# Will this change to a Trainium2 kernel pass its check?

The kernel runs 3 model parts in a row (beit, qwen317, starcoder3) on the 8 cores of one Trainium2 chip. It is written with Tile and Bass and kept as a source tree under src/, which a build step joins into one file. The check builds it, runs it in the instruction-level simulator with the race detector on, and compares the outputs with a reference. The source before the change passes.

## The change

~~~diff
--- a/src/beit/attn.py
+++ b/src/beit/attn.py
@@ -2,7 +2,7 @@
 from src.beit.config import ORDER, TILES
 from src.common import clock, exchange, stream
 from src.common.kit import ACT, FREE, MAX
-UNITS = 2 * TILES
+UNITS, DEPTH = 2 * TILES, 3
 SEMS = ("a_s", "a_max", "a_exp", "a_rec", "a_pt", "a_pd", "a_pa", "a_av", "a_mix", "a_sent")
 REMOTE = ("a_in",)
 def emptied(s, u):
@@ -10,41 +10,43 @@
 def pe(k):
     nc, s, p, pT, v = k.nc.tensor, k.sem, k.sb("b_p"), k.sb("b_pT"), k.sb("b_v")
     clock.spin(k, 3, 6)
-    nc.wait_ge(s["l_qe"], 2 * TILES)
+    nc.wait_ge(s["l_z"], 2)
+    nc.wait_ge(s["l_qe"], 3 * TILES)
     nc.wait_ge(s["l_ve"], TILES)
     stream.landed(k, nc, load.TOEP)
-    scores(k, 0)
-    scores(k, 1)
+    for u in range(DEPTH):
+        scores(k, u)
     for u in range(UNITS):
-        r = u % 2
         nc.wait_ge(s["a_exp"], u + 1)
-        if u >= 2:
-            nc.wait_ge(*emptied(s, u - 2))
-        t = k.bank_bf(4 + r)
+        if u:
+            nc.wait_ge(*emptied(s, u - 1))
         for c in range(TILES):
-            tr = nc.transpose(t[:, c * 128 : (c + 1) * 128], p[:, r, c * 128 : (c + 1) * 128], k.sb("ident")[:])
+            tr = nc.transpose(k.bank_bf(6)[:, c * 128 : (c + 1) * 128], p[:, u % DEPTH, c * 128 : (c + 1) * 128], k.sb("ident")[:])
         tr.then_inc(s["a_pt"], 1)
-        if u + 2 < UNITS:
-            scores(k, u + 2)
+        if u + DEPTH < UNITS:
+            scores(k, u + DEPTH)
         nc.wait_ge(*emptied(s, u))
-        if u >= 2:
-            nc.wait_ge(s["a_mix"], u - 1)
+        if u:
+            nc.wait_ge(s["a_mix"], u)
+        head = u % 2 * 64
         for c in range(TILES):
-            mm = nc.matmul(k.bank(6 + r)[:, 0:64], pT[:, r, c * 128 : (c + 1) * 128], v[:, c, r * 64 : r * 64 + 64], start=c == 0, stop=c == TILES - 1)
+            mm = nc.matmul(k.bank(7)[:, 0:64], pT[:, u % 2, c * 128 : (c + 1) * 128], v[:, c, head : head + 64], start=c == 0, stop=c == TILES - 1)
         mm.then_inc(s["a_av"], 1)
 def scores(k, u):
-    nc, i, r = k.nc.tensor, ORDER[u // 2], u % 2
-    ps, at, u0 = k.bank(2 * r, 2), slice(r * 64, r * 64 + 64), 512 - 128 * i
+    nc, i, head = k.nc.tensor, ORDER[u // 2], u % 2
+    ps, u0 = banks(k, u), 512 - 128 * i
     for lo, hi in ((0, 512), (512, 640)):
-        nc.matmul(ps[:, lo:hi], k.sb("flip")[:], k.sb("b_toep")[:, r, u0 + lo : u0 + hi], start=True, stop=False)
-        mm = nc.matmul(ps[:, lo:hi], k.sb("b_qT")[at, i * 128 : (i + 1) * 128], k.sb("b_kT")[at, lo:hi], start=False, stop=True)
+        nc.matmul(ps[:, lo:hi], k.sb("flip")[:], k.sb("b_toep")[:, head, u0 + lo : u0 + hi], start=True, stop=False)
+        mm = nc.matmul(ps[:, lo:hi], k.sb("b_qT")[:, head, i * 128 : (i + 1) * 128], k.sb("b_kT")[:, lo:hi], start=False, stop=True)
     mm.then_inc(k.sem["a_s"], 1)
+def banks(k, u):
+    return k.bank(2 * (u % DEPTH), 2)
 def dve(k):
     nc, s = k.nc.vector, k.sem
     for u in range(UNITS + 1):
         if u < UNITS:
             nc.wait_ge(s["a_s"], u + 1)
-            nc.tensor_reduce(k.sb("b_nmax")[:, u : u + 1], k.bank(2 * (u % 2), 2)[:, 0:640], axis=FREE, op=MAX, negate=True).then_inc(s["a_max"], 1)
+            nc.tensor_reduce(k.sb("b_nmax")[:, u : u + 1], banks(k, u)[:, 0:640], axis=FREE, op=MAX, negate=True).then_inc(s["a_max"], 1)
         if u >= 1:
             n = u - 1
             nc.wait_ge(s["a_exp"], n + 1)
@@ -53,26 +55,26 @@
                 nc.wait_ge(s["a_pt"], n + 1)
                 if n >= 2:
                     nc.wait_ge(s["a_av"], n - 1)
-                nc.tensor_copy(k.sb("b_pT")[:, n % 2, :], k.bank_bf(4 + n % 2)[:, 0:640]).then_inc(s["a_pd"], 1)
+                nc.tensor_copy(k.sb("b_pT")[:, n % 2, :], k.bank_bf(6)[:, 0:640]).then_inc(s["a_pd"], 1)
 def act(k):
     nc, s = k.nc.scalar, k.sem
     for u in range(UNITS + 2):
         if u < UNITS:
             nc.wait_ge(s["a_max"], u + 1)
-            if u >= 2:
-                nc.wait_ge(s["a_pt"], u - 1)
-            nc.activation(k.sb("b_p")[:, u % 2, :], k.bank(2 * (u % 2), 2)[:, 0:640], ACT.Exp, bias=k.sb("b_nmax")[:, u : u + 1],
+            if u >= DEPTH:
+                nc.wait_ge(s["a_pt"], u - DEPTH + 1)
+            nc.activation(k.sb("b_p")[:, u % DEPTH, :], banks(k, u)[:, 0:640], ACT.Exp, bias=k.sb("b_nmax")[:, u : u + 1],
                           accum_out=k.sb("b_sum")[:, u : u + 1]).then_inc(s["a_exp"], 1)
         if 1 <= u <= UNITS and u % 4 == 0:
             n = u - 1
             nc.wait_ge(s["a_pt"], n + 1)
             nc.wait_ge(s["a_av"], n - 1)
-            nc.activation(k.sb("b_pT")[:, 1, :], k.bank_bf(5)[:, 0:640], ACT.Copy).then_inc(s["a_pa"], 1)
+            nc.activation(k.sb("b_pT")[:, 1, :], k.bank_bf(6)[:, 0:640], ACT.Copy).then_inc(s["a_pa"], 1)
         if u >= 2:
             n = u - 2
             nc.wait_ge(s["a_av"], n + 1)
             nc.wait_ge(s["a_rec"], n + 1)
-            nc.activation(k.sb("b_mix")[:, n // 2, n % 2 * 64 : n % 2 * 64 + 64], k.bank(6 + n % 2)[:, 0:64], ACT.Copy,
+            nc.activation(k.sb("b_mix")[:, n // 2, n % 2 * 64 : n % 2 * 64 + 64], k.bank(7)[:, 0:64], ACT.Copy,
                           scale=k.sb("b_rec")[:, n : n + 1]).then_inc(s["a_mix"], 1)
 def pool(k):
     for a in range(TILES):
--- a/src/beit/fold.py
+++ b/src/beit/fold.py
@@ -1,6 +1,6 @@
 from src.beit import load
 from src.beit.config import FT
-from src.common import stream
+from src.common import consts, stream
 from src.common.consts import VECS, column
 from src.common.kit import ACT, ADD, F32, MUL
 SEMS = ("w_pool", "w_act", "w_b", "w_d")
@@ -10,38 +10,40 @@
         stream.landed(k, engine, load.WQKV + m)
 def scale_pool(k):
     nc, s = k.nc.gpsimd, k.sem
-    nc.wait_ge(s["c_d"], VECS[0])
+    nc.wait_ge(s["w_d"], 1)
     ready(k, nc)
     for j in range(FT):
         if j not in ON_ACT:
-            nc.tensor_scalar(k.sb("b_wf")[:, j, :], k.sb("b_wqkv")[:, j, :], column(k, "beit_g_a", j), 0.0, MUL, ADD).then_inc(s["w_pool"], 1)
+            nc.tensor_scalar(k.sb("b_wf")[:, :, j, :], k.sb("b_wqkv")[:, :, j, :], k.sb("b_g32")[:, j : j + 1], 0.0, MUL, ADD).then_inc(s["w_pool"], 1)
 def scale_act(k):
     nc, s = k.nc.scalar, k.sem
-    nc.wait_ge(s["c_d"], VECS[0])
+    nc.wait_ge(s["w_d"], 1)
     ready(k, nc)
     for j in ON_ACT:
-        nc.activation(k.sb("b_wf")[:, j, :], k.sb("b_wqkv")[:, j, :], ACT.Copy, scale=column(k, "beit_g_a", j)).then_inc(s["w_act"], 1)
+        nc.activation(k.sb("b_wf")[:, :, j, :], k.sb("b_wqkv")[:, :, j, :], ACT.Copy, scale=k.sb("b_g32")[:, j : j + 1]).then_inc(s["w_act"], 1)
 def bias_pe(k):
-    nc, s, w, b = k.nc.tensor, k.sem, k.sb("b_wqkv"), k.sb("b_bab")
+    nc, s, w, b = k.nc.tensor, k.sem, k.sb("b_wqkv"), k.sb("b_gb")[:, 1, :]
     nc.wait_ge(s["w_d"], 1)
     ready(k, nc)
     for n in range(2):
         for j in range(FT):
-            mm = nc.matmul(k.bank(3)[:, n : n + 1], w[:, j, n * 128 : (n + 1) * 128], b[:, j : j + 1], start=j == 0, stop=j == FT - 1)
+            mm = nc.matmul(k.bank(3)[:, n : n + 1], w[:, n, j, :], b[:, j : j + 1], start=j == 0, stop=j == FT - 1)
     mm.then_inc(s["w_b"], 1)
     for j in range(FT):
-        mm = nc.matmul(k.bank(3)[0:1, 128:256], b[:, j : j + 1], w[:, j, 256:384], start=j == 0, stop=j == FT - 1)
+        mm = nc.matmul(k.bank(3)[0:1, 128:256], b[:, j : j + 1], w[:, 2, j, :], start=j == 0, stop=j == FT - 1)
     mm.then_inc(s["w_b"], 1)
     nc.wait_ge(s["w_d"], 4)
     nc.matmul(k.bank(2)[:, 0:128], k.sb("b_one")[0:1, :], k.sb("b_vrow")[0:1, :], start=True, stop=True).then_inc(s["w_b"], 1)
 def first_dve(k):
     nc, s = k.nc.vector, k.sem
-    nc.wait_ge(s["c_d"], VECS[0])
-    nc.tensor_copy(k.sb("b_bab")[:], column(k, "beit_b_a", 0, 8)).then_inc(s["w_d"], 1)
+    nc.wait_ge(s["b_ga"], 32)
     nc.memset(k.sb("b_one")[0:1, :], 1.0)
+    nc.tensor_copy(k.sb("b_g32")[:], k.sb("b_gb")[:, 0, :]).then_inc(s["w_d"], 1)
 def bias_dve(k):
     nc, s = k.nc.vector, k.sem
     nc.wait_ge(s["w_b"], 2)
+    consts.vecs_dve(k, 0)
+    nc.wait_ge(s["c_d"], VECS[0])
     nc.tensor_scalar(k.sb("b_q8")[:], k.bank(3)[:, 0:1], column(k, "beit_b_q", 0), 0.125, ADD, MUL).then_inc(s["w_d"], 1)
     nc.tensor_scalar(k.sb("b_kb")[:], k.bank(3)[:, 1:2], column(k, "beit_b_k", 0), 0.0, ADD, ADD).then_inc(s["w_d"], 1)
     nc.tensor_copy(k.sb("b_vrow")[0:1, :], k.bank(3)[0:1, 128:256]).then_inc(s["w_d"], 1)
--- a/src/beit/ln1.py
+++ b/src/beit/ln1.py
@@ -3,7 +3,7 @@
 from src.common import clock, consts, stream
 from src.common.counts import ROOT_LN1, STAT_LN1
 from src.common.kit import ACT, ADD, MUL, SUB
-SEMS = ("l_st", "l_hn", "l_tr", "l_ev", "l_qk", "l_v", "l_qe", "l_ve")
+SEMS = ("l_z", "l_st", "l_hn", "l_tr", "l_ev", "l_qk", "l_v", "l_qe", "l_ve")
 def dve(k):
     nc, s = k.nc.vector, k.sem
     x, h, bn, mv, rs = k.sb("b_x"), k.sb("b_h"), k.sb("b_bn"), k.sb("b_mv"), k.sb("b_rs")
@@ -21,7 +21,6 @@
             nc.wait_ge(s["flip"], ROOT_LN1 + n + 1)
             nc.tensor_scalar(h[:, n, :], x[:, n, :], mv[:, n, 0:1], rs[:, n : n + 1], SUB, MUL).then_inc(s["l_hn"], 1)
         if i == 0:
-            consts.vecs_dve(k, 0)
             fold.first_dve(k)
         if i == 1:
             fold.bias_dve(k)
@@ -36,6 +35,10 @@
             if n == 0:
                 nc.wait_ge(s["w_d"], 5)
             nc.tensor_tensor(k.sb("b_v")[:, n, :], k.bank(6 + n % 2)[:, 0:128], k.sb("b_bvb")[:], ADD).then_inc(s["l_ve"], 1)
+def zeros_dve(k):
+    for head in range(2):
+        other = slice(64 - head * 64, 128 - head * 64)
+        k.nc.vector.memset(k.sb("b_qT")[other, head, :], 0.0).then_inc(k.sem["l_z"], 1)
 def act(k):
     nc, s, hT = k.nc.scalar, k.sem, k.sb("b_hT")
     for i in range(TILES + 3):
@@ -54,7 +57,9 @@
             nc.wait_ge(s["l_qk"], 2 * n + 2)
             if n == 0:
                 nc.wait_ge(s["w_d"], 3)
-            nc.activation(k.sb("b_qT")[:, at], ps[:, 0:128], ACT.Identity, bias=k.sb("b_q8")[:], scale=0.125).then_inc(s["l_qe"], 1)
+            for head in range(2):
+                own = slice(head * 64, head * 64 + 64)
+                nc.activation(k.sb("b_qT")[own, head, at], ps[own, 0:128], ACT.Identity, bias=k.sb("b_q8")[own], scale=0.125).then_inc(s["l_qe"], 1)
             nc.activation(k.sb("b_kT")[:, at], ps[:, 128:256], ACT.Identity, bias=k.sb("b_kb")[:]).then_inc(s["l_qe"], 1)
 def pe(k):
     nc, s, h, hT, w = k.nc.tensor, k.sem, k.sb("b_h"), k.sb("b_hT"), k.sb("b_wf")
@@ -64,7 +69,7 @@
             if i >= 2:
                 nc.wait_ge(s["l_ev"], i - 1)
             for j in range(FT):
-                t = nc.transpose(k.bank_bf(i % 2)[:, j * 128 : (j + 1) * 128], h[:, i, j * 128 : (j + 1) * 128], k.sb("ident")[:])
+                t = nc.transpose(k.bank_bf(i % 2)[:, j * 128 : (j + 1) * 128], h[:, i, j::FT], k.sb("ident")[:])
             t.then_inc(s["l_tr"], 1)
         if i == 0:
             fold.bias_pe(k)
@@ -81,12 +86,12 @@
                 nc.wait_ge(s["w_act"], len(fold.ON_ACT))
             nc.wait_ge(s["l_ev"], n + 1)
             if n >= 2:
-                nc.wait_ge(s["l_qe"], 2 * (n - 1))
+                nc.wait_ge(s["l_qe"], 3 * (n - 1))
                 nc.wait_ge(s["l_ve"], n - 1)
             at = slice(n * 128, (n + 1) * 128)
             for m in range(3):
                 for j in range(FT):
-                    wj, hj = w[:, j, m * 128 : (m + 1) * 128], hT[:, j, at]
+                    wj, hj = w[:, m, j, :], hT[:, j, at]
                     out = k.bank(6 + n % 2)[:, 0:128] if m == 2 else k.bank(4 + n % 2)[:, m * 128 : (m + 1) * 128]
                     mm = nc.matmul(out, hj if m == 2 else wj, wj if m == 2 else hj, start=j == 0, stop=j == FT - 1)
                 mm.then_inc(s["l_v" if m == 2 else "l_qk"], 1)
--- a/src/beit/load.py
+++ b/src/beit/load.py
@@ -4,11 +4,11 @@
 from src.common.kit import ADD, MUL
 WQKV, BV, SMALL, TOEP, WO, WUP, WDOWN, END = 2, 8, 9, 16, 17, 19, 20, 21
 X = (0, 1, 5, 6, 7)
-SEMS = ("b_pre",)
+SEMS = ("b_pre", "b_ga")
 def loads(k, pid):
     x, wq = k.ins["beit_x"], k.sb("b_wqkv")
     tiles = [(k.sb("b_x")[:, i, :], x[i * 128 : (i + 1) * 128, :], None) for i in range(TILES)]
-    weights = [(wq[:, :, n * 128 : (n + 1) * 128], rows(k, f"beit_w_{name}"), None) for n, name in enumerate(("q", "k", "v"))]
+    weights = [(wq[:, n, :, :], by_eight(k.ins[f"beit_w_{name}"][:, :]), None) for n, name in enumerate(("q", "k", "v"))]
     out = tiles[:2] + weights + tiles[2:]
     out.append((k.sb("b_bv")[:], k.ins["beit_b_v"][:].partition_broadcast(128), None))
     out += [(k.sb(name)[:], k.ins[src][:].partition_broadcast(80), None) for name, src in (("b_bo", "beit_b_o"), ("b_lsa", "beit_ls_a"))]
@@ -20,9 +20,14 @@
     wo = rows(k, "beit_w_o")
     out += [(k.sb("b_wo")[:, j : j + 4, :], wo[:, j : j + 4, :], None) for j in (0, 4)]
     out.append((k.sb("b_wup")[:], rows(k, "beit_w_up"), None))
-    out.append((k.sb("b_wdown")[:], rows(k, "beit_w_down"), (("l_qe", 2 * TILES), ("l_ve", TILES))))
+    out.append((k.sb("b_wdown")[:], rows(k, "beit_w_down"), (("l_qe", 3 * TILES), ("l_ve", TILES))))
     assert len(out) == END
     return out
+def by_eight(w):
+    return w.rearrange("(p j) c -> p j c", j=8)
+def gains(k, engine):
+    for n, name in enumerate(("beit_g_a", "beit_b_a")):
+        engine.dma_start(out=k.sb("b_gb")[:, n, :], in_=k.ins[name][:].rearrange("(p j) -> p j", j=8)).then_inc(k.sem["b_ga"], 16)
 def rows(k, name):
     return k.ins[name][:, :].rearrange("(j p) c -> p j c", p=128)
 def small_dve(k):
--- a/src/beit/plan.py
+++ b/src/beit/plan.py
@@ -2,15 +2,16 @@
 from src.common.kit import BF, F32
 from src.common.layout import ACTS, TAIL, W1
 def plan():
-    weights, _ = stack(W1, ("b_toep", (128, 2, 1152), BF), ("b_wqkv", (128, 8, 384), BF), ("b_wo", (128, 8, 1024), BF),
+    weights, _ = stack(W1, ("b_toep", (128, 2, 1152), BF), ("b_wqkv", (128, 3, 8, 128), BF), ("b_wo", (128, 8, 1024), BF),
                        ("b_wup", (128, 8, 512), BF), ("b_wdown", (128, 4, 1024), BF))
-    folded, _ = stack(W1 + 35_328, ("b_wf", (128, 8, 384), BF), ("b_bvb", (128, 128), F32), ("b_vrow", (1, 128), F32), ("b_one", (1, 128), F32), ("b_bab", (128, 8), BF),
+    folded, _ = stack(W1 + 35_328, ("b_wf", (128, 3, 8, 128), BF), ("b_bvb", (128, 128), F32), ("b_vrow", (1, 128), F32), ("b_one", (1, 128), F32),
                       ("b_kb", (128, 1), F32))
-    packs, _ = stack(ACTS + 40_960, ("vec_rows0", (128, 128), BF), ("vec_rows1", (128, 128), BF), ("vec_rows2", (128, 128), BF))
+    weights2, _ = stack(ACTS + 40_960, ("b_p", (128, 3, 640), BF))
+    packs, _ = stack(ACTS + 55_296, ("vec_rows0", (128, 128), BF), ("vec_rows1", (128, 128), BF), ("vec_rows2", (128, 128), BF))
     first, _ = stack(ACTS, ("b_x", (128, 5, 1024), BF), ("b_hT", (128, 8, 640), BF))
-    attn, end = stack(ACTS + 20_480, ("b_qT", (128, 640), BF), ("b_kT", (128, 640), BF), ("b_v", (128, 5, 128), BF),
-                      ("b_p", (128, 2, 640), BF), ("b_pT", (128, 2, 640), BF), ("b_mix", (128, 5, 128), BF))
-    assert end == ACTS + 30_720
+    attn, end = stack(ACTS + 20_480, ("b_qT", (128, 2, 640), BF), ("b_kT", (128, 640), BF), ("b_v", (128, 5, 128), BF),
+                      ("b_pT", (128, 2, 640), BF), ("b_mix", (128, 5, 128), BF), ("b_gb", (128, 2, 8), BF), ("b_g32", (128, 8), F32))
+    assert end <= ACTS + 30_720
     ring, _ = stack(ACTS + 30_720, ("b_h", (128, 5, 1024), BF))
     mlp, _ = stack(ACTS, ("b_h2T_all", (128, 8, 8, 80), BF), ("b_recv", (128, 5, 1024), BF), ("b_part", (128, 5, 1024), BF),
                    ("b_hidT", (128, 4, 640), BF), ("b_h2", (80, 1024), BF), ("b_h2T", (128, 8, 80), BF))
@@ -21,5 +22,5 @@
                       ("b_bdl", (128, 8), F32), ("b_lsmT", (128, 8), F32), ("b_xbT", (128, 5, 8, 16), F32), ("b_y0T", (128, 5, 128), BF),
                       ("b_ytmp", (128, 2, 8, 16), F32), ("b_ysq", (128, 2, 128), BF), ("b_y0", (128, 5, 128), BF))
     assert end <= TAIL, end - ACTS
-    return weights + packs + folded + first + attn + ring + mlp + keep
+    return weights + weights2 + packs + folded + first + attn + ring + mlp + keep
 
--- a/src/common/consts.py
+++ b/src/common/consts.py
@@ -1,7 +1,7 @@
 from concourse import mybir
 from src.common.kit import ADD, BF, F32, FREE
 PACKS = (
-    (("beit_g_a", 8), ("beit_b_a", 8), ("beit_b_q", 1), ("beit_b_k", 1)),
+    (("beit_b_q", 1), ("beit_b_k", 1)),
     (("beit_g_m", 8), ("beit_b_m", 8), ("beit_b_up", 4), ("beit_b_down", 8), ("beit_ls_m", 8)),
     (("qwen317_g_a", 16), ("qwen317_g_m", 16), ("starcoder3_g_m", 24), ("starcoder3_b_m", 24), ("starcoder3_b_up", 6)),
 )
--- a/src/qwen/load.py
+++ b/src/qwen/load.py
@@ -7,16 +7,17 @@
 END = WDOWN + 6
 SEMS = ("q_small_in",)
 def loads(k):
-    mixed, normed, handed, joined = (("a_in", 80),), (("h_in3", 16),), (("y_in1", 16),), (("h2_in0", 16),)
+    mixed, normed, handed = (("a_in", 80),), (("h_in3", 16),), (("y_in1", 16),)
+    gate_up = (mixed, normed, normed, normed, handed, handed)
     out = []
     for name, lo, n in (("q", 0, 256), ("k", 256, 128), ("v", 384, 128)):
         out.append((k.sb("q_wqkv")[:, :, lo : lo + n], rows(k, f"qwen317_w_{name}"), None))
     out.append((k.sb("q_wo")[:], rows(k, "qwen317_w_o"), mixed))
     for c in range(3):
         for n, name in enumerate(("gate", "up")):
-            out.append((k.sb("q_wgu")[:, c, n, :, :], rows(k, f"qwen317_w_{name}")[:, :, c * 256 : (c + 1) * 256], handed if c else normed))
+            out.append((k.sb("q_wgu")[:, c, n, :, :], rows(k, f"qwen317_w_{name}")[:, :, c * 256 : (c + 1) * 256], gate_up[2 * c + n]))
     down = rows(k, "qwen317_w_down")
-    out += [(k.sb("q_wdown")[:, m, :], down[:, m, :], joined) for m in range(6)]
+    out += [(k.sb("q_wdown")[:, m, :], down[:, m, :], handed) for m in range(6)]
     assert len(out) == END - WQKV
     return out
 def small_sp(k):
--- a/src/schedule.py
+++ b/src/schedule.py
@@ -56,26 +56,27 @@
     for a in (0, 1):
         for u in range(3 * a, 3 * a + 3):
             q_mlp.up_pe(k, u)
+            if u == 3:
+                s_norm.sum_pe(k, 0)
             if u == 4:
-                s_norm.sum_pe(k, 0)
-        if a:
-            s_norm.total_pe(k, 0)
+                s_norm.total_pe(k, 0)
         mlp.down_pe(k, Q, a)
     s_norm.rows_pe(k, 0)
     for a in (0, 1):
         for u in range(3 * a, 3 * a + 3):
             s_mlp.up_pe(k, u)
+            if u == 1:
+                s_norm.sum_pe(k, 1)
             if u == 2:
-                s_norm.sum_pe(k, 1)
+                s_norm.total_pe(k, 1)
             if u == 4:
                 s_mlp.sum_pe(k, 0)
-        if a == 0:
-            s_norm.total_pe(k, 1)
         mlp.down_pe(k, S, a)
         if a == 0:
             s_norm.rows_pe(k, 1)
     s_mlp.sum_pe(k, 1)
 def act(k):
+    b_load.gains(k, k.nc.scalar)
     consts.loads(k, k.nc.scalar, 0)
     b_ln1.act(k)
     b_attn.act(k)
@@ -110,17 +111,19 @@
     for u in (0, 1, 2):
         q_mlp.up_act(k, u)
     mlp.down_act(k, Q, 0)
-    for u in (3, 4):
-        q_mlp.up_act(k, u)
+    q_mlp.up_act(k, 3)
     s_norm.out_act(k, 0)
+    q_mlp.up_act(k, 4)
+    s_norm.root_act(k, 0)
+    k.warm("Silu", 6)
     q_mlp.up_act(k, 5)
-    s_norm.root_act(k, 0)
     mlp.down_act(k, Q, 1)
     s_norm.rows_act(k, 0)
     k.warm("Gelu_apprx_tanh", 4)
-    for u in (0, 1, 2):
+    for u in (0, 1):
         s_mlp.up_act(k, u)
     s_norm.out_act(k, 1)
+    s_mlp.up_act(k, 2)
     s_norm.root_act(k, 1)
     k.warm("Gelu_apprx_tanh", 5)
     mlp.down_act(k, S, 0)
@@ -130,6 +133,7 @@
     mlp.down_act(k, S, 1)
 def dve(k):
     consts.dve(k)
+    b_ln1.zeros_dve(k)
     b_ln1.dve(k)
     consts.dve_late(k)
     b_load.small_dve(k)
@@ -166,11 +170,11 @@
         q_mlp.up_dve(k, u)
     mlp.down_dve(k, Q, 0)
     q_mlp.up_dve(k, 3)
+    s_norm.out_dve(k, 0)
     q_mlp.up_dve(k, 4)
-    s_norm.out_dve(k, 0)
-    q_mlp.up_dve(k, 5)
     s_norm.moments_dve(k, 0)
     s_norm.norm_dve(k, 0)
+    q_mlp.up_dve(k, 5)
     mlp.down_dve(k, Q, 1)
     s_norm.out_dve(k, 1)
     s_norm.moments_dve(k, 1)
--- a/src/star/load.py
+++ b/src/star/load.py
@@ -16,7 +16,7 @@
         out.append((k.sb("s_bd")[:, n, :], bias[n].unsqueeze(1).to_broadcast([8, 16, 128]), None))
     down = rows(k, "starcoder3_w_down")
     for m in range(2 * CHUNKS):
-        out.append((k.sb("s_wdown")[:, m, :], down[:, m, :], (("m_u", 4 + m // 2),)))
+        out.append((k.sb("s_wdown")[:, m, :], down[:, m, :], (("m_u", 4), ("p_in0", 16)) if m < 2 else (("m_u", 6), ("h3_in0", 16))))
     assert len(out) == END - WUP
     return out
 
~~~

## Review

The diff empties pack 0 in src/common/consts.py of beit_g_a and beit_b_a and moves the call of consts.vecs_dve(k, 0) into fold.bias_dve. This read opens src/common/consts.py, named in the diff, to ask how packs are loaded, who increments c_d, which bank vecs uses, and what VECS[0] counts.

~~~text
$ cat -n src/common/consts.py | sed -n '1,80p'
1	from concourse import mybir
2	from src.common.kit import ADD, BF, F32, FREE
3	PACKS = (
4	    (("beit_g_a", 8), ("beit_b_a", 8), ("beit_b_q", 1), ("beit_b_k", 1)),
5	    (("beit_g_m", 8), ("beit_b_m", 8), ("beit_b_up", 4), ("beit_b_down", 8), ("beit_ls_m", 8)),
6	    (("qwen317_g_a", 16), ("qwen317_g_m", 16), ("starcoder3_g_m", 24), ("starcoder3_b_m", 24), ("starcoder3_b_up", 6)),
7	)
8	WIDTH = tuple(sum(n for _, n in pack) for pack in PACKS)
9	SEMS = ("c_pool", "c_d", "c_v0", "c_v1", "c_v2", "c_p")
10	VECS = (7, 8, 9)
11	PLACE = ((7, 0), (2, 0), (2, 64))
12	MASKED = -1e30
13	def rows():
14	    return [("ident", (128, 128), BF), ("flip", (128, 128), BF), ("pick", (128, 16), BF), ("spread", (128, 240), BF), ("ident32", (128, 128), F32), ("ones", (128, 128), BF),
15	            *((f"vecs{p}", (128, w), F32) for p, w in enumerate(WIDTH)),
16	            ("mask", (128, 128), BF), ("warm", (128, 8), F32), ("ones32", (128, 1), F32), ("twos32", (128, 1), F32), ("eps6", (128, 1), F32), ("eps5", (128, 1), F32)]
17	def column(k, name, j, n=1):
18	    for p, pack in enumerate(PACKS):
19	        at = 0
20	        for other, count in pack:
21	            if other == name:
22	                return k.sb(f"vecs{p}")[:, at + j : at + j + n]
23	            at += count
24	    raise KeyError(name)
25	def loads(k, engine, p):
26	    at = 0
27	    for name, n in PACKS[p]:
28	        src = k.ins[name][:].rearrange("(j f) -> j f", f=128)
29	        engine.dma_start(out=k.sb(f"vec_rows{p}")[at : at + n, :], in_=src).then_inc(k.sem[f"c_v{p}"], 16)
30	        at += n
31	def pool(k):
32	    nc, s = k.nc.gpsimd, k.sem["c_pool"]
33	    for name in ("ident", "flip", "mask"):
34	        nc.memset(k.sb(name)[:], 0.0).then_inc(s, 1)
35	    differ, least = mybir.AluOpType.not_equal, mybir.AluOpType.is_ge
36	    for n, (name, step, base, op, fill) in enumerate((("ident", -1, 0, differ, 1.0), ("flip", 1, -127, differ, 1.0), ("mask", -1, 0, least, MASKED))):
37	        t = k.sb(name)[:]
38	        nc.wait_ge(s, n + 1)
39	        nc.affine_select(out=t, in_=t, pattern=[[step, 128]], compare_op=op, fill=fill, base=base, channel_multiplier=1).then_inc(s, 1)
40	def dve(k):
41	    nc, s = k.nc.vector, k.sem
42	    for name, value in (("eps6", 1e-6), ("eps5", 1e-5), ("ones", 1.0), ("ones32", 1.0), ("twos32", 2.0), ("spread", 0.0)):
43	        nc.memset(k.sb(name)[:], value).then_inc(s["c_d"], 1)
44	def turned(k, p):
45	    return k.bank_bf(PLACE[p][0])[:, PLACE[p][1] : PLACE[p][1] + WIDTH[p]]
46	def vecs_dve(k, p):
47	    k.nc.vector.wait_ge(k.sem["c_p"], 3 if p else 1)
48	    k.nc.vector.tensor_copy(k.sb(f"vecs{p}")[:], turned(k, p)).then_inc(k.sem["c_d"], 1)
49	def dve_late(k):
50	    nc, s, ident = k.nc.vector, k.sem, k.sb("ident")
51	    nc.wait_ge(s["c_pool"], 4)
52	    nc.tensor_copy(k.sb("ident32")[:], ident[:]).then_inc(s["c_d"], 1)
53	    with k.nc.allow_low_precision("sums of zeros and one 1 are exact"):
54	        nc.tensor_reduce(k.sb("pick")[:], ident[:].rearrange("p (r q) -> p q r", q=16), axis=FREE, op=ADD).then_inc(s["c_d"], 1)
55	    nc.wait_ge(s["c_d"], 11)
56	    nc.tensor_copy(k.sb("spread")[:, 112:128], k.sb("pick")[:]).then_inc(s["c_d"], 1)
57	def pe(k, p):
58	    nc, s, n = k.nc.tensor, k.sem, WIDTH[p]
59	    nc.wait_ge(s["c_pool"], 4)
60	    nc.wait_ge(s[f"c_v{p}"], 16 * len(PACKS[p]))
61	    nc.transpose(turned(k, p), k.sb(f"vec_rows{p}")[0:n, :], k.sb("ident")[0:n, 0:n]).then_inc(s["c_p"], 1)
~~~

Lines 11, 40-48 and 57-61 show pack 0 turned into bank 7 at column 0, c_v0 awaited at 16 per name, c_p raised by the transpose, c_d reaching 7 after six memsets and the copy of pack 0 at line 48. The diff moves that copy into fold.bias_dve, called by src/beit/ln1.py. This read asks which instructions in ln1 write bank 7 and how they stand to that copy.

~~~text
$ cat -n src/beit/ln1.py | sed -n '1,80p'
1	from src.beit import fold, load
2	from src.beit.config import FT, TILES
3	from src.common import clock, consts, stream
4	from src.common.counts import ROOT_LN1, STAT_LN1
5	from src.common.kit import ACT, ADD, MUL, SUB
6	SEMS = ("l_st", "l_hn", "l_tr", "l_ev", "l_qk", "l_v", "l_qe", "l_ve")
7	def dve(k):
8	    nc, s = k.nc.vector, k.sem
9	    x, h, bn, mv, rs = k.sb("b_x"), k.sb("b_h"), k.sb("b_bn"), k.sb("b_mv"), k.sb("b_rs")
10	    for i in range(TILES + 4):
11	        if i < TILES:
12	            stream.landed(k, nc, load.X[i])
13	            for c in range(2):
14	                nc.bn_stats(out=bn[:, i, c, :], in_=x[:, i, c * 512 : (c + 1) * 512]).then_inc(s["l_st"], 1)
15	            nc.wait_ge(s["l_st"], 2 * i + 2)
16	            nc.bn_aggr(out=mv[:, i, :], in_=bn[:, i, :, :]).then_inc(s["stat"], 1)
17	        if 1 <= i <= TILES:
18	            n = i - 1
19	            nc.wait_ge(s["root"], ROOT_LN1 + n + 1)
20	            nc.reciprocal(rs[:, n : n + 1], rs[:, n : n + 1]).then_inc(s["flip"], 1)
21	            nc.wait_ge(s["flip"], ROOT_LN1 + n + 1)
22	            nc.tensor_scalar(h[:, n, :], x[:, n, :], mv[:, n, 0:1], rs[:, n : n + 1], SUB, MUL).then_inc(s["l_hn"], 1)
23	        if i == 0:
24	            consts.vecs_dve(k, 0)
25	            fold.first_dve(k)
26	        if i == 1:
27	            fold.bias_dve(k)
28	        if i == 2:
29	            fold.value_dve(k)
30	        if i == TILES + 3:
31	            consts.vecs_dve(k, 1)
32	            consts.vecs_dve(k, 2)
33	        if i >= 4:
34	            n = i - 4
35	            nc.wait_ge(s["l_v"], n + 1)
36	            if n == 0:
37	                nc.wait_ge(s["w_d"], 5)
38	            nc.tensor_tensor(k.sb("b_v")[:, n, :], k.bank(6 + n % 2)[:, 0:128], k.sb("b_bvb")[:], ADD).then_inc(s["l_ve"], 1)
39	def act(k):
40	    nc, s, hT = k.nc.scalar, k.sem, k.sb("b_hT")
41	    for i in range(TILES + 3):
42	        if i < TILES:
43	            nc.wait_ge(s["stat"], STAT_LN1 + i + 1)
44	            nc.activation(k.sb("b_rs")[:, i : i + 1], k.sb("b_mv")[:, i, 1:2], ACT.Sqrt, bias=k.sb("eps6")[:]).then_inc(s["root"], 1)
45	        if i == 1:
46	            fold.scale_act(k)
47	        if 2 <= i <= TILES + 1:
48	            n = i - 2
49	            nc.wait_ge(s["l_tr"], n + 1)
50	            nc.activation(hT[:, :, n * 128 : (n + 1) * 128], k.bank_bf(n % 2).rearrange("p (j t) -> p j t", j=FT), ACT.Copy).then_inc(s["l_ev"], 1)
51	        if i >= 3:
52	            n = i - 3
53	            ps, at = k.bank(4 + n % 2), slice(n * 128, (n + 1) * 128)
54	            nc.wait_ge(s["l_qk"], 2 * n + 2)
55	            if n == 0:
56	                nc.wait_ge(s["w_d"], 3)
57	            nc.activation(k.sb("b_qT")[:, at], ps[:, 0:128], ACT.Identity, bias=k.sb("b_q8")[:], scale=0.125).then_inc(s["l_qe"], 1)
58	            nc.activation(k.sb("b_kT")[:, at], ps[:, 128:256], ACT.Identity, bias=k.sb("b_kb")[:]).then_inc(s["l_qe"], 1)
59	def pe(k):
60	    nc, s, h, hT, w = k.nc.tensor, k.sem, k.sb("b_h"), k.sb("b_hT"), k.sb("b_wf")
61	    for i in range(TILES + 1):
62	        if i < TILES:
63	            nc.wait_ge(s["l_hn"], i + 1)
64	            if i >= 2:
65	                nc.wait_ge(s["l_ev"], i - 1)
66	            for j in range(FT):
67	                t = nc.transpose(k.bank_bf(i % 2)[:, j * 128 : (j + 1) * 128], h[:, i, j * 128 : (j + 1) * 128], k.sb("ident")[:])
68	            t.then_inc(s["l_tr"], 1)
69	        if i == 0:
70	            fold.bias_pe(k)
71	            clock.spin(k, 7, 4)
72	        if i == TILES:
73	            nc.wait_ge(s["w_d"], 5)
74	            consts.pe(k, 1)
75	            consts.pe(k, 2)
76	            clock.spin(k, 3, 4)
77	        if i >= 1:
78	            n = i - 1
79	            if n == 0:
80	                nc.wait_ge(s["w_pool"], FT - len(fold.ON_ACT))
~~~

Bank 7 is written at line 71 and read at line 38 for odd n: the spin follows fold.bias_pe, whose wait for w_d 4 is met only after the moved copy on the DVE, so that side looks closed; where pack 0 is turned stays open. Hazards: memory moved in plan.py, early loads, l_qe readers, moved norm steps. Which tiles lie over b_p and the moved packs?

~~~text
$ cat -n src/beit/plan.py | sed -n '1,26p'
1	from src.common.arena import stack
2	from src.common.kit import BF, F32
3	from src.common.layout import ACTS, TAIL, W1
4	def plan():
5	    weights, _ = stack(W1, ("b_toep", (128, 2, 1152), BF), ("b_wqkv", (128, 8, 384), BF), ("b_wo", (128, 8, 1024), BF),
6	                       ("b_wup", (128, 8, 512), BF), ("b_wdown", (128, 4, 1024), BF))
7	    folded, _ = stack(W1 + 35_328, ("b_wf", (128, 8, 384), BF), ("b_bvb", (128, 128), F32), ("b_vrow", (1, 128), F32), ("b_one", (1, 128), F32), ("b_bab", (128, 8), BF),
8	                      ("b_kb", (128, 1), F32))
9	    packs, _ = stack(ACTS + 40_960, ("vec_rows0", (128, 128), BF), ("vec_rows1", (128, 128), BF), ("vec_rows2", (128, 128), BF))
10	    first, _ = stack(ACTS, ("b_x", (128, 5, 1024), BF), ("b_hT", (128, 8, 640), BF))
11	    attn, end = stack(ACTS + 20_480, ("b_qT", (128, 640), BF), ("b_kT", (128, 640), BF), ("b_v", (128, 5, 128), BF),
12	                      ("b_p", (128, 2, 640), BF), ("b_pT", (128, 2, 640), BF), ("b_mix", (128, 5, 128), BF))
13	    assert end == ACTS + 30_720
14	    ring, _ = stack(ACTS + 30_720, ("b_h", (128, 5, 1024), BF))
15	    mlp, _ = stack(ACTS, ("b_h2T_all", (128, 8, 8, 80), BF), ("b_recv", (128, 5, 1024), BF), ("b_part", (128, 5, 1024), BF),
16	                   ("b_hidT", (128, 4, 640), BF), ("b_h2", (80, 1024), BF), ("b_h2T", (128, 8, 80), BF))
17	    keep, end = stack(ACTS + 40_960, ("b_x1", (80, 1024), F32), ("b_xb", (80, 1024), F32), ("b_bo", (80, 1024), BF),
18	                      ("b_lsa", (80, 1024), BF), ("b_mixo", (80, 1024), BF), ("b_mixT", (128, 8, 80), BF), ("b_bv", (128, 128), BF),
19	                      ("b_xown", (80, 1024), BF), ("b_bn", (128, 5, 2, 6), F32), ("b_mv", (128, 5, 2), F32), ("b_rs", (128, 5), F32),
20	                      ("b_nmax", (128, 10), F32), ("b_sum", (128, 10), F32), ("b_rec", (128, 10), F32), ("b_q8", (128, 1), F32),
21	                      ("b_bdl", (128, 8), F32), ("b_lsmT", (128, 8), F32), ("b_xbT", (128, 5, 8, 16), F32), ("b_y0T", (128, 5, 128), BF),
22	                      ("b_ytmp", (128, 2, 8, 16), F32), ("b_ysq", (128, 2, 128), BF), ("b_y0", (128, 5, 128), BF))
23	    assert end <= TAIL, end - ACTS
24	    return weights + packs + folded + first + attn + ring + mlp + keep
~~~

Lines 14-22 put b_x1, 4096 bytes, at ACTS + 40_960 and b_mixT, 1280 bytes, at ACTS + 55_296, after b_x1, b_xb, b_bo, b_lsa and b_mixo. So b_p would lie inside b_x1 in partitions 0-79 and the packs inside b_mixT. Who touches b_x1, b_mixT, a removed name, l_qe or the changed gates over all of src/?

~~~text
$ grep -rnE 'b_x1"|b_mixT|b_bab|beit_[gb]_a"|vec_rows|l_qe|"m_u"|a_in\b|h_in3|h_in\{|y_in1|h2_in0|p_in0|h3_in0|::[A-Z]' src
src/qwen/mlp.py:23:    mm.then_inc(s["m_u"], 1)
src/qwen/mlp.py:26:    nc.wait_ge(s["m_u"], u + 1)
src/qwen/load.py:10:    mixed, normed, handed, joined = (("a_in", 80),), (("h_in3", 16),), (("y_in1", 16),), (("h2_in0", 16),)
src/qwen/oproj.py:8:REMOTE = ("o_in0", "o_in1", "h2_in0", "h2_in1")
src/common/mlp.py:4:SEMS = ("m_u", "m_s", "m_h", "m_d", "m_ed", "m_ea", "p_sent")
src/common/mlp.py:5:REMOTE = ("p_in0", "p_in1", "p_in2", "p_in3")
src/common/consts.py:4:    (("beit_g_a", 8), ("beit_b_a", 8), ("beit_b_q", 1), ("beit_b_k", 1)),
src/common/consts.py:29:        engine.dma_start(out=k.sb(f"vec_rows{p}")[at : at + n, :], in_=src).then_inc(k.sem[f"c_v{p}"], 16)
src/common/consts.py:61:    nc.transpose(turned(k, p), k.sb(f"vec_rows{p}")[0:n, :], k.sb("ident")[0:n, 0:n]).then_inc(s["c_p"], 1)
src/beit/tail.py:7:REMOTE = ("y_in0", "y_in1", "ss_in0", "ss_in1", "y0_in0", "y0_in1")
src/beit/mlp.py:15:        nc.wait_ge(s[f"h_in{p}"], exchange.LANDED)
src/beit/attn.py:7:REMOTE = ("a_in",)
src/beit/attn.py:13:    nc.wait_ge(s["l_qe"], 2 * TILES)
src/beit/attn.py:80:        exchange.scatter(k, k.sb("b_mixo")[a * 16 : (a + 1) * 16, :], k.sb("b_mix")[:, a, :], "R (S q) f -> S q (R f)", "a_in", "a_sent")
src/beit/plan.py:7:    folded, _ = stack(W1 + 35_328, ("b_wf", (128, 8, 384), BF), ("b_bvb", (128, 128), F32), ("b_vrow", (1, 128), F32), ("b_one", (1, 128), F32), ("b_bab", (128, 8), BF),
src/beit/plan.py:9:    packs, _ = stack(ACTS + 40_960, ("vec_rows0", (128, 128), BF), ("vec_rows1", (128, 128), BF), ("vec_rows2", (128, 128), BF))
src/beit/plan.py:17:    keep, end = stack(ACTS + 40_960, ("b_x1", (80, 1024), F32), ("b_xb", (80, 1024), F32), ("b_bo", (80, 1024), BF),
src/beit/plan.py:18:                      ("b_lsa", (80, 1024), BF), ("b_mixo", (80, 1024), BF), ("b_mixT", (128, 8, 80), BF), ("b_bv", (128, 128), BF),
src/beit/fold.py:17:            nc.tensor_scalar(k.sb("b_wf")[:, j, :], k.sb("b_wqkv")[:, j, :], column(k, "beit_g_a", j), 0.0, MUL, ADD).then_inc(s["w_pool"], 1)
src/beit/fold.py:23:        nc.activation(k.sb("b_wf")[:, j, :], k.sb("b_wqkv")[:, j, :], ACT.Copy, scale=column(k, "beit_g_a", j)).then_inc(s["w_act"], 1)
src/beit/fold.py:25:    nc, s, w, b = k.nc.tensor, k.sem, k.sb("b_wqkv"), k.sb("b_bab")
src/beit/fold.py:40:    nc.tensor_copy(k.sb("b_bab")[:], column(k, "beit_b_a", 0, 8)).then_inc(s["w_d"], 1)
src/beit/load.py:23:    out.append((k.sb("b_wdown")[:], rows(k, "beit_w_down"), (("l_qe", 2 * TILES), ("l_ve", TILES))))
src/beit/ln1.py:6:SEMS = ("l_st", "l_hn", "l_tr", "l_ev", "l_qk", "l_v", "l_qe", "l_ve")
src/beit/ln1.py:57:            nc.activation(k.sb("b_qT")[:, at], ps[:, 0:128], ACT.Identity, bias=k.sb("b_q8")[:], scale=0.125).then_inc(s["l_qe"], 1)
src/beit/ln1.py:58:            nc.activation(k.sb("b_kT")[:, at], ps[:, 128:256], ACT.Identity, bias=k.sb("b_kb")[:]).then_inc(s["l_qe"], 1)
src/beit/ln1.py:84:                nc.wait_ge(s["l_qe"], 2 * (n - 1))
src/beit/oproj.py:9:REMOTE = ("h_in0", "h_in1", "h_in2", "h_in3")
src/beit/oproj.py:14:    nc.wait_ge(s["a_in"], exchange.LANDED * TILES)
src/beit/oproj.py:22:            mm = nc.matmul(k.bank(2 + n)[0:OWN, :], k.sb("b_mixT")[:, j, :], k.sb("b_wo")[:, j, n * 512 : (n + 1) * 512], start=j == 0, stop=j == FT - 1)
src/beit/oproj.py:27:        t = nc.transpose(k.bank(6 + j // HALF)[:, j % HALF * OWN : (j % HALF + 1) * OWN], k.sb("b_x1")[:, j * 128 : (j + 1) * 128], k.sb("ident32")[0:OWN, 0:OWN])
src/beit/oproj.py:46:    nc, s, x1, xb = k.nc.vector, k.sem, k.sb("b_x1"), k.sb("b_xb")
src/beit/oproj.py:49:    nc.tensor_copy(k.sb("b_mixT")[:, 0:HALF, :], k.bank_bf(0)[:, 0 : HALF * OWN].rearrange("p (j t) -> p j t", t=OWN)).then_inc(s["o_d"], 1)
src/beit/oproj.py:79:    nc.activation(k.sb("b_mixT")[:, HALF:FT, :], k.bank_bf(1)[:, 0 : HALF * OWN].rearrange("p (j t) -> p j t", t=OWN), ACT.Copy).then_inc(s["o_a"], 1)
src/beit/oproj.py:83:    nc.activation(k.sb("b_h2")[:, 512:1024], k.sb("b_x1")[:, 512:1024], ACT.Identity, bias=k.sb("b_rs")[0:OWN, 1:2], scale=k.sb("b_rs")[0:OWN, 0:1]).then_inc(s["o_a"], 1)
src/beit/oproj.py:93:        exchange.spread(k, k.sb("b_h2T_all")[:, :, at, :], k.sb("b_h2T")[:, at, :], "R p j t -> S p R j t", f"h_in{p}", "h_sent")
src/star/norm.py:7:REMOTE = ("h3_in0", "h3_in1", "y1_in")
src/star/mlp.py:25:    mm.then_inc(s["m_u"], 1)
src/star/mlp.py:29:    nc.wait_ge(s["m_u"], n + 1)
src/star/load.py:19:        out.append((k.sb("s_wdown")[:, m, :], down[:, m, :], (("m_u", 4 + m // 2),)))
~~~

In b_x1 the DVE, PE and ACT of src/beit/oproj.py appear (lines 46, 27, 83); b_mixT is written at lines 49 and 79; l_qe sits in ln1, attn pe and the b_wdown gate, each edited. The diff also loosens gates in src/qwen/load.py. Where do W1, q_wgu and q_wdown lie in memory?

~~~text
$ grep -rnE 'stack\(|^(W1|W2|ACTS|TAIL|CONST|[A-Z0-9_, ]+) = .*[0-9]_[0-9]{3}|\("q_w|"s_wup|"s_wdown"|LANDED =|CHUNKS =|UNITS =|y_in1|OWN =' src
src/qwen/mlp.py:21:            w = k.sb("q_wgu")[:, c, n // 2, j, n % 2 * 128 : n % 2 * 128 + 128]
src/qwen/plan.py:6:    weights, end = stack(W2, ("q_wqkv", (128, 16, 512), BF), ("q_wo", (128, 2, 2048), BF), ("q_wgu", (128, 3, 2, 16, 256), BF), ("q_wdown", (128, 6, 2048), BF))
src/qwen/plan.py:8:    early, end = stack(TAIL, ("q_ss", (16, 2), F32), ("q_ss_all", (128, 2), F32), ("q_cs", (128, 2, 2, 64), BF), ("q_gn", (128, 2, 128), BF))
src/qwen/plan.py:9:    attn, end = stack(W1, ("q_tab", (128, 2, 4, 3, 64), F32), ("q_un", (128, 2, 512), F32), ("q_rope", (128, 2, 4, 3, 64), F32), ("q_junk", (128, 3, 128), BF),
src/qwen/plan.py:13:    handed, _ = stack(W1 + 27_136, ("b_hg", (128, 2, 256), BF))
src/qwen/plan.py:14:    recv, end = stack(W1 + 35_328, ("q_recv_o", (128, 2, 2048), BF))
src/qwen/plan.py:16:    recv2, _ = stack(W2, ("q_recv", (128, 2, 2048), BF))
src/qwen/plan.py:17:    wide, _ = stack(ACTS, ("q_h_all", (128, 2, 8, 256), BF), ("q_h2_all", (128, 2, 8, 256), BF))
src/qwen/plan.py:18:    turned = stack(ACTS + 8_192, ("q_hT0", (128, 16, 128), BF))[0] + stack(ACTS + 30_720, ("q_hT1", (128, 16, 128), BF))[0]
src/qwen/plan.py:19:    part, _ = stack(ACTS + 30_720, ("q_part", (128, 2, 2048), BF))
src/qwen/plan.py:20:    acts, end = stack(ACTS + 40_960, ("q_x1T", (128, 2, 256), F32), ("q_h2T", (128, 2, 256), BF), ("q_y1T", (128, 2, 256), BF), ("q_y1", (128, 2, 256), BF),
src/qwen/load.py:6:WDOWN = WGU + 6
src/qwen/load.py:10:    mixed, normed, handed, joined = (("a_in", 80),), (("h_in3", 16),), (("y_in1", 16),), (("h2_in0", 16),)
src/qwen/load.py:13:        out.append((k.sb("q_wqkv")[:, :, lo : lo + n], rows(k, f"qwen317_w_{name}"), None))
src/qwen/load.py:14:    out.append((k.sb("q_wo")[:], rows(k, "qwen317_w_o"), mixed))
src/qwen/load.py:17:            out.append((k.sb("q_wgu")[:, c, n, :, :], rows(k, f"qwen317_w_{name}")[:, :, c * 256 : (c + 1) * 256], handed if c else normed))
src/qwen/load.py:19:    out += [(k.sb("q_wdown")[:, m, :], down[:, m, :], joined) for m in range(6)]
src/qwen/qkv.py:31:        mm = nc.matmul(k.bank(a), k.sb(f"q_hT{a}")[:, j, :], k.sb("q_wqkv")[:, j, :], start=j == 0, stop=j == FT - 1)
src/qwen/oproj.py:19:            mm = nc.matmul(k.bank(4 + c), k.sb("q_mixT")[:, a, g, :], k.sb("q_wo")[:, g, c * 512 : (c + 1) * 512], start=g == 0, stop=g == 1)
src/main.py:41:        rows, end = arena.stack(CONSTS, *consts.rows())
src/common/arena.py:3:SIZE = 212_832
src/common/arena.py:17:def stack(offset, *rows):
src/common/mlp.py:8:    if u % CHUNKS == 0 and M.first:
src/common/layout.py:2:W1 = 3_328
src/common/layout.py:3:W2 = W1 + 43_520
src/common/layout.py:4:ACTS = W2 + 98_304
src/common/layout.py:5:TAIL = ACTS + 66_176
src/beit/config.py:4:OWN = 80
src/beit/tail.py:7:REMOTE = ("y_in0", "y_in1", "ss_in0", "ss_in1", "y0_in0", "y0_in1")
src/beit/attn.py:5:UNITS = 2 * TILES
src/beit/plan.py:5:    weights, _ = stack(W1, ("b_toep", (128, 2, 1152), BF), ("b_wqkv", (128, 8, 384), BF), ("b_wo", (128, 8, 1024), BF),
src/beit/plan.py:7:    folded, _ = stack(W1 + 35_328, ("b_wf", (128, 8, 384), BF), ("b_bvb", (128, 128), F32), ("b_vrow", (1, 128), F32), ("b_one", (1, 128), F32), ("b_bab", (128, 8), BF),
src/beit/plan.py:9:    packs, _ = stack(ACTS + 40_960, ("vec_rows0", (128, 128), BF), ("vec_rows1", (128, 128), BF), ("vec_rows2", (128, 128), BF))
src/beit/plan.py:10:    first, _ = stack(ACTS, ("b_x", (128, 5, 1024), BF), ("b_hT", (128, 8, 640), BF))
src/beit/plan.py:11:    attn, end = stack(ACTS + 20_480, ("b_qT", (128, 640), BF), ("b_kT", (128, 640), BF), ("b_v", (128, 5, 128), BF),
src/beit/plan.py:14:    ring, _ = stack(ACTS + 30_720, ("b_h", (128, 5, 1024), BF))
src/beit/plan.py:15:    mlp, _ = stack(ACTS, ("b_h2T_all", (128, 8, 8, 80), BF), ("b_recv", (128, 5, 1024), BF), ("b_part", (128, 5, 1024), BF),
src/beit/plan.py:17:    keep, end = stack(ACTS + 40_960, ("b_x1", (80, 1024), F32), ("b_xb", (80, 1024), F32), ("b_bo", (80, 1024), BF),
src/star/mlp.py:11:    down, down_load, part, recv = "s_wdown", load.WDOWN, "s_part", "s_recv"
src/star/mlp.py:23:            w = k.sb("s_wup")[:, j, c * CHUNK + m * 128 : c * CHUNK + m * 128 + 128]
(48 lines in all)
~~~

src/qwen/plan.py line 6 puts the q_ weights at W2, which src/common/layout.py starts after W1's 43_520 bytes, with b_x1 and the packs in ACTS; the beit stacks stay in W1 and ACTS. Hunks of src/schedule.py move PE norm steps. This read asks where pack 0 is turned and which PE steps surround the moves.

~~~text
$ cat -n src/schedule.py | sed -n '10,88p'
10	from src.qwen import load as q_load
11	from src.qwen import mlp as q_mlp
12	from src.qwen import oproj as q_oproj
13	from src.qwen import qkv as q_qkv
14	from src.star import load as s_load
15	from src.star import mlp as s_mlp
16	from src.star import norm as s_norm
17	Q, S = q_mlp.M, s_mlp.M
18	def pe(k):
19	    k.nc.tensor.wait_ge(k.sem["c_pool"], 4)
20	    clock.spin(k, 3, 6)
21	    consts.pe(k, 0)
22	    clock.spin(k, 3, 3)
23	    b_ln1.pe(k)
24	    b_attn.pe(k)
25	    b_oproj.pe(k)
26	    b_mlp.up_pe(k)
27	    for a in range(5):
28	        b_mlp.down_pe(k, a)
29	        if a in (2, 3):
30	            b_tail.reduce_pe(k, a - 2)
31	    q_qkv.pe(k, 0, 0, 16)
32	    for a in (0, 1):
33	        b_tail.square_pe(k, a)
34	    for a in (2, 3, 4):
35	        b_tail.reduce_pe(k, a)
36	    for a in (0, 1):
37	        b_tail.rows_pe(k, a)
38	    q_qkv.pe(k, 1, 0, 8)
39	    q_attn.turn_pe(k, 0)
40	    q_qkv.pe(k, 1, 8, 12)
41	    q_attn.scores_pe(k, 0)
42	    q_qkv.pe(k, 1, 12, 16)
43	    for a in (2, 3, 4):
44	        b_tail.rows_pe(k, a)
45	    q_attn.weights_pe(k, 0)
46	    q_attn.mix_pe(k, 0)
47	    q_oproj.pe(k, 0)
48	    q_attn.turn_pe(k, 1)
49	    q_attn.scores_pe(k, 1)
50	    q_attn.weights_pe(k, 1)
51	    q_attn.mix_pe(k, 1)
52	    q_oproj.pe(k, 1)
53	    for a in (0, 1):
54	        q_oproj.sum_pe(k, a)
55	        q_oproj.square_pe(k, a)
56	    for a in (0, 1):
57	        for u in range(3 * a, 3 * a + 3):
58	            q_mlp.up_pe(k, u)
59	            if u == 4:
60	                s_norm.sum_pe(k, 0)
61	        if a:
62	            s_norm.total_pe(k, 0)
63	        mlp.down_pe(k, Q, a)
64	    s_norm.rows_pe(k, 0)
65	    for a in (0, 1):
66	        for u in range(3 * a, 3 * a + 3):
67	            s_mlp.up_pe(k, u)
68	            if u == 2:
69	                s_norm.sum_pe(k, 1)
70	            if u == 4:
71	                s_mlp.sum_pe(k, 0)
72	        if a == 0:
73	            s_norm.total_pe(k, 1)
74	        mlp.down_pe(k, S, a)
75	        if a == 0:
76	            s_norm.rows_pe(k, 1)
77	    s_mlp.sum_pe(k, 1)
78	def act(k):
79	    consts.loads(k, k.nc.scalar, 0)
80	    b_ln1.act(k)
81	    b_attn.act(k)
82	    b_oproj.act(k)
83	    b_mlp.up_act(k)
84	    for a in range(5):
85	        b_mlp.down_act(k, a)
86	        if a in (2, 3):
87	            b_tail.square_act(k, a - 2)
88	    q_qkv.order_act(k, 0)
~~~

Lines 20-23 turn pack 0 into bank 7 on the PE before b_ln1.pe, so line 71's bank 7 spin and later bank 7 matmuls come after, closing that bank. The diff moves s_norm.sum_pe and total_pe between q_mlp.up_pe steps. This read asks which banks, tiles and semaphores those norm steps use and what each waits for.

~~~text
$ cat -n src/star/norm.py | sed -n '1,80p'
1	from src.common import exchange, rows
2	from src.common.consts import column
3	from src.common.counts import ROOT_STAR, STAT_STAR
4	from src.common.kit import ACT, ADD, FREE, MUL, SUB
5	from src.star.config import D, FT, WRAP
6	SEMS = ("f_p", "f_d", "f_sq", "f_rows")
7	REMOTE = ("h3_in0", "h3_in1", "y1_in")
8	def sum_pe(k, a):
9	    nc, s = k.nc.tensor, k.sem
10	    nc.wait_ge(s[f"p_in{a}"], exchange.LANDED)
11	    nc.wait_ge(*((s["f_d"], 4) if a else (s["root"], ROOT_STAR)))
12	    rows.add_up(k, k.bank(3), k.sb("q_recv")[:, a, :], WRAP).then_inc(s["f_p"], 1)
13	def out_dve(k, a):
14	    nc, s, y1 = k.nc.vector, k.sem, k.sb("q_y1T")[:, a, :]
15	    nc.wait_ge(s["f_p"], 3 * a + 1)
16	    nc.tensor_tensor(y1, k.bank(3)[:, 0:256], k.sb("q_x1T")[:, a, :], ADD).then_inc(s["f_d"], 1)
17	    nc.wait_ge(s["f_d"], 8 * a + 1)
18	    tok = k.sb("r_tok")[:, a, :].rearrange("p (h s q) -> p s h q", h=2, q=16)
19	    halves = y1.rearrange("p (h n q) -> p h q n", h=2, q=16)
20	    nc.tensor_reduce(tok[:, 0, :, :], halves, axis=FREE, op=ADD)
21	    nc.wait_ge(s["f_sq"], a + 1)
22	    nc.tensor_reduce(tok[:, 1, :, :], k.sb("r_sq")[:, a, :].rearrange("p (h n q) -> p h q n", h=2, q=16), axis=FREE, op=ADD).then_inc(s["stat"], 1)
23	def out_act(k, a):
24	    nc, s = k.nc.scalar, k.sem
25	    nc.wait_ge(s["f_d"], 8 * a + 1)
26	    nc.activation(k.sb("r_sq")[:, a, :], k.sb("q_y1T")[:, a, :], ACT.Square).then_inc(s["f_sq"], 1)
27	def rows_pe(k, a):
28	    nc, s = k.nc.tensor, k.sem
29	    nc.wait_ge(s["f_d"], 8 * a + 1)
30	    if a:
31	        nc.wait_ge(s["f_rows"], a)
32	    for n in range(2):
33	        at = slice(n * 128, (n + 1) * 128)
34	        t = nc.transpose(k.bank_bf(2)[:, at], k.sb("q_y1T")[:, a, at], k.sb("ident")[:])
35	    t.then_inc(s["f_p"], 1)
36	def total_pe(k, a):
37	    nc, s, tok = k.nc.tensor, k.sem, k.sb("r_tok")[:, a, :]
38	    nc.wait_ge(s["stat"], STAT_STAR + a + 1)
39	    nc.matmul(k.bank(3)[:, 256:288], k.sb("twos32")[:].to_broadcast([128, 128]), tok[:, 0:32], start=True, stop=False)
40	    nc.matmul(k.bank(3)[:, 256:288], k.sb("ones32")[:].to_broadcast([128, 128]), tok[:, 32:64], start=False, stop=True).then_inc(s["f_p"], 1)
41	def rows_act(k, a):
42	    nc, s = k.nc.scalar, k.sem
43	    nc.wait_ge(s["f_p"], 3 * a + 3)
44	    nc.activation(k.sb("q_y1")[:, a, :], k.bank_bf(2)[:, 0:256], ACT.Copy).then_inc(s["f_rows"], 1)
45	def rows_pool(k, a):
46	    k.nc.gpsimd.wait_ge(k.sem["f_rows"], a + 1)
47	    for n in range(2):
48	        out = k.y1_all[a * 128 : (a + 1) * 128, n * 1024 : (n + 1) * 1024]
49	        exchange.spread(k, out, k.sb("q_y1")[:, a, n * 128 : (n + 1) * 128], "R (j q) c -> S (R q) (j c)", "y1_in", "sent", q=16)
50	def moments_dve(k, a):
51	    nc, s, ps = k.nc.vector, k.sem, k.bank(3)
52	    mean, sq, var = (k.sb("s_mom")[:, a, n * 16 : (n + 1) * 16] for n in range(3))
53	    nc.wait_ge(s["f_p"], 3 * a + 2)
54	    nc.tensor_scalar(mean, ps[:, 256:272], 1.0 / D, 0.0, MUL, ADD).then_inc(s["f_d"], 1)
55	    nc.wait_ge(s["f_d"], 8 * a + 2)
56	    nc.tensor_tensor(sq, mean, mean, MUL).then_inc(s["f_d"], 1)
57	    nc.wait_ge(s["f_d"], 8 * a + 3)
58	    nc.scalar_tensor_tensor(var, ps[:, 272:288], 1.0 / D, sq, MUL, SUB).then_inc(s["f_d"], 1)
59	def root_act(k, a):
60	    nc, s = k.nc.scalar, k.sem
61	    nc.wait_ge(s["f_d"], 8 * a + 4)
62	    nc.activation(k.sb("r_rs")[:, a, :], k.sb("s_mom")[:, a, 32:48], ACT.Sqrt, bias=k.sb("eps5")[:]).then_inc(s["root"], 1)
63	def norm_dve(k, a):
64	    nc, s, rs, y1 = k.nc.vector, k.sem, k.sb("r_rs")[:, a, :], k.sb("q_y1T")[:, a, :]
65	    t, g, h = k.sb("s_t")[:, a, :], k.sb("r_g")[:, a, :], k.sb("s_h")[:, a, :]
66	    nc.tensor_tensor(rows.tiles(t), rows.tiles(y1), rows.each_tile(k.sb("s_mom")[:, a, 0:16], WRAP), SUB).then_inc(s["f_d"], 1)
67	    nc.wait_ge(s["root"], ROOT_STAR + a + 1)
68	    nc.reciprocal(rs, rs).then_inc(s["flip"], 1)
69	    nc.wait_ge(s["flip"], ROOT_STAR + a + 1)
70	    nc.wait_ge(s["f_d"], 8 * a + 5)
71	    nc.tensor_tensor(rows.tiles(t), rows.tiles(t), rows.each_tile(rs, WRAP), MUL).then_inc(s["f_d"], 1)
72	    nc.wait_ge(s["f_d"], 8 * a + 6)
73	    for lo, hi in ((0, WRAP), (WRAP, FT)):
74	        gain = rows.each_token(column(k, "starcoder3_g_m", lo, hi - lo), hi - lo)
75	        op = nc.tensor_tensor(rows.tiles(g[:, lo * 16 : hi * 16]), rows.tiles(t[:, 0 : (hi - lo) * 16]), gain, MUL)
76	    op.then_inc(s["f_d"], 1)
77	    nc.wait_ge(s["f_d"], 8 * a + 7)
78	    nc.tensor_tensor(rows.tiles(h), rows.tiles(g), rows.each_token(column(k, "starcoder3_b_m", 0, FT), FT), ADD).then_inc(s["f_d"], 1)
79	def norm_pool(k, a):
80	    k.nc.gpsimd.wait_ge(k.sem["f_d"], 8 * a + 8)
~~~

The same hunks of src/schedule.py place s_norm steps among q_mlp.up_pe, q_mlp.up_dve, q_mlp.up_act, s_mlp.up_act and mlp.down. Beside the norm file, this read opens src/common/mlp.py, printed earlier as the owner of m_u, m_h, p_in0 and p_in1. Which banks do the down steps use, and who raises p_in0?

~~~text
$ cat -n src/common/mlp.py | sed -n '1,80p'
1	from src.common import exchange, stream
2	from src.common.kit import ACT, BF
3	CHUNKS, CHUNK = 3, 256
4	SEMS = ("m_u", "m_s", "m_h", "m_d", "m_ed", "m_ea", "p_sent")
5	REMOTE = ("p_in0", "p_in1", "p_in2", "p_in3")
6	ROWS = [("m_hid", (128, 2, 6, 128), BF), ("m_silu", (128, 2, CHUNK), BF)]
7	def free(k, engine, M, u):
8	    if u % CHUNKS == 0 and M.first:
9	        engine.wait_ge(k.sem["m_d"], M.before * (u // CHUNKS + 1))
10	def down_pe(k, M, a):
11	    nc, s = k.nc.tensor, k.sem
12	    nc.wait_ge(s["m_h"], M.unit + CHUNKS * (a + 1))
13	    for c in range(M.chunks):
14	        n = M.first + M.chunks * a + c
15	        if c >= 4:
16	            nc.wait_ge(s["m_ea" if c % 2 else "m_ed"], (n - 4) // 2 + 1)
17	        elif c == 0 and n:
18	            nc.wait_ge(s["m_ed"], n // 2)
19	            nc.wait_ge(s["m_ea"], n // 2)
20	        for m in range(6):
21	            if a == 0 and c == 0:
22	                stream.landed(k, nc, M.down_load + m)
23	            mm = nc.matmul(k.bank(4 + c % 4), k.sb("m_hid")[:, a, m, :], k.sb(M.down)[:, m, c * 512 : (c + 1) * 512], start=m == 0, stop=m == 5)
24	        mm.then_inc(s["m_d"], 1)
25	def down_dve(k, M, a):
26	    empty(k, k.nc.vector, M, a, 0)
27	def down_act(k, M, a):
28	    empty(k, k.nc.scalar, M, a, 1)
29	def empty(k, engine, M, a, odd):
30	    s = k.sem
31	    if M.sent:
32	        engine.wait_ge(s["p_sent"], M.sent)
33	    for c in range(odd, M.chunks, 2):
34	        engine.wait_ge(s["m_d"], M.first + M.chunks * a + c + 1)
35	        out, ps = k.sb(M.part)[:, a, c * 512 : (c + 1) * 512], k.bank(4 + c % 4)
36	        if odd:
37	            engine.activation(out, ps, ACT.Copy).then_inc(s["m_ea"], 1)
38	        else:
39	            engine.tensor_copy(out, ps).then_inc(s["m_ed"], 1)
40	def down_pool(k, M, a):
41	    nc, s, n = k.nc.gpsimd, k.sem, M.first + M.chunks * (a + 1)
42	    nc.wait_ge(s["m_ed"], n // 2)
43	    nc.wait_ge(s["m_ea"], n // 2)
44	    exchange.scatter(k, k.sb(M.recv)[:, a, :], k.sb(M.part)[:, a, :], "R (S q) c -> S (R q) c", f"p_in{M.half + a}", "p_sent")
~~~

The norm lines use bank 3 for sums at 0:256 and totals at 256:288, bank 2 for rows, and f_p steps keep their order; src/common/mlp.py lines 40-44 raise p_in0. Still open: W2 tenants, a warm slot 6, the emptied helper and the banks of up_pe. What does the whole tree print for W2 and warm?

~~~text
$ grep -rnE '\bW2\b|warm\(|k\.sb\("warm"\)|return .*a_p|s_mlp\.up|q_mlp\.up|s_norm\.(out|norm|moments|rows)|assert end' src
src/qwen/plan.py:4:from src.common.layout import ACTS, TAIL, W1, W2
src/qwen/plan.py:6:    weights, end = stack(W2, ("q_wqkv", (128, 16, 512), BF), ("q_wo", (128, 2, 2048), BF), ("q_wgu", (128, 3, 2, 16, 256), BF), ("q_wdown", (128, 6, 2048), BF))
src/qwen/plan.py:7:    assert end == ACTS
src/qwen/plan.py:12:    assert end <= W1 + 27_136, end - W1
src/qwen/plan.py:15:    assert end == W2
src/qwen/plan.py:16:    recv2, _ = stack(W2, ("q_recv", (128, 2, 2048), BF))
src/qwen/plan.py:23:    assert end <= ACTS + 58_880, end - ACTS
src/qwen/qkv.py:53:    k.warm("Exp", a)
src/main.py:42:        assert end <= W1, end
src/schedule.py:58:            q_mlp.up_pe(k, u)
src/schedule.py:64:    s_norm.rows_pe(k, 0)
src/schedule.py:67:            s_mlp.up_pe(k, u)
src/schedule.py:76:            s_norm.rows_pe(k, 1)
src/schedule.py:105:    k.warm("Sqrt", 2)
src/schedule.py:109:    k.warm("Silu", 3)
src/schedule.py:111:        q_mlp.up_act(k, u)
src/schedule.py:114:        q_mlp.up_act(k, u)
src/schedule.py:115:    s_norm.out_act(k, 0)
src/schedule.py:116:    q_mlp.up_act(k, 5)
src/schedule.py:119:    s_norm.rows_act(k, 0)
src/schedule.py:120:    k.warm("Gelu_apprx_tanh", 4)
src/schedule.py:122:        s_mlp.up_act(k, u)
src/schedule.py:123:    s_norm.out_act(k, 1)
src/schedule.py:125:    k.warm("Gelu_apprx_tanh", 5)
src/schedule.py:127:    s_norm.rows_act(k, 1)
src/schedule.py:129:        s_mlp.up_act(k, u)
src/schedule.py:164:    q_mlp.up_dve(k, 0)
src/schedule.py:166:        q_mlp.up_dve(k, u)
src/schedule.py:168:    q_mlp.up_dve(k, 3)
src/schedule.py:169:    q_mlp.up_dve(k, 4)
src/schedule.py:170:    s_norm.out_dve(k, 0)
src/schedule.py:171:    q_mlp.up_dve(k, 5)
src/schedule.py:172:    s_norm.moments_dve(k, 0)
src/schedule.py:173:    s_norm.norm_dve(k, 0)
src/schedule.py:175:    s_norm.out_dve(k, 1)
src/schedule.py:176:    s_norm.moments_dve(k, 1)
src/schedule.py:177:    s_norm.norm_dve(k, 1)
src/schedule.py:206:    s_norm.norm_pool(k, 0)
src/schedule.py:208:    s_norm.rows_pool(k, 0)
src/schedule.py:210:    s_norm.norm_pool(k, 1)
(53 lines in all)
~~~

The same grep list leaves unit banks unprinted. src/qwen/mlp.py, named by line 21 of the tile grep and by q_mlp.up_pe in the diff, decides whether sum_pe and total_pe on bank 3 may cross an up unit. Which banks, tiles and waits do up_pe, up_act and up_dve carry?

~~~text
$ cat -n src/qwen/mlp.py | sed -n '1,60p'
1	from src.common import exchange, stream
2	from src.common.kit import ACT, MUL
3	from src.common.mlp import CHUNK, CHUNKS
4	from src.qwen import load
5	from src.qwen.config import FT
6	SEMS = ()
7	class M:
8	    down, down_load, part, recv = "q_wdown", load.WDOWN, "q_part", "q_recv"
9	    unit, half, first, chunks, sent = 0, 0, 0, 4, 32
10	def up_pe(k, u):
11	    nc, s, a, c = k.nc.tensor, k.sem, u // CHUNKS, u % CHUNKS
12	    if a == 0:
13	        stream.landed(k, nc, load.WGU + 2 * c)
14	        stream.landed(k, nc, load.WGU + 2 * c + 1)
15	    if c == 0:
16	        nc.wait_ge(s[f"h2_in{a}"], exchange.LANDED)
17	    if u >= 2:
18	        nc.wait_ge(s["m_h"], u - 1)
19	    for n in range(4):
20	        for j in range(FT):
21	            w = k.sb("q_wgu")[:, c, n // 2, j, n % 2 * 128 : n % 2 * 128 + 128]
22	            mm = nc.matmul(k.bank(u % 2)[:, n * 128 : (n + 1) * 128], w, k.sb("q_h2_all")[:, a, :, j * 16 : (j + 1) * 16], start=j == 0, stop=j == FT - 1)
23	    mm.then_inc(s["m_u"], 1)
24	def up_act(k, u):
25	    nc, s = k.nc.scalar, k.sem
26	    nc.wait_ge(s["m_u"], u + 1)
27	    if u >= 2:
28	        nc.wait_ge(s["m_h"], u - 1)
29	    nc.activation(k.sb("m_silu")[:, u % 2, :], k.bank(u % 2)[:, 0:CHUNK], ACT.Silu).then_inc(s["m_s"], 1)
30	def up_dve(k, u):
31	    nc, s, a, c = k.nc.vector, k.sem, u // CHUNKS, u % CHUNKS
32	    nc.wait_ge(s["m_s"], u + 1)
33	    out = k.sb("m_hid")[:, a, 2 * c : 2 * c + 2, :].rearrange("p m t -> p (m t)")
34	    nc.tensor_tensor(out, k.bank(u % 2)[:, CHUNK : 2 * CHUNK], k.sb("m_silu")[:, u % 2, :], MUL).then_inc(s["m_h"], 1)
~~~

src/qwen/mlp.py uses banks 0 and 1, frees each by m_h u - 1, and the printed warm slots stop at 5, so bank 3 and slot 6 look unshared; the helper emptied stayed unprinted. The gates of src/qwen/load.py and src/star/load.py remain open. Who else sits in W2, and how does the queue issue gated loads?

~~~text
$ grep -rnE 'W2 \+|\(W2|import.*W2|dma_start\(|gate|for sem, |\*needs|return \(?s\[|loads\(k|def landed|def put|s_load|"s_wdown", \(' src
src/qwen/attn.py:57:    nc.tensor_reduce(mx, k.bank(3)[:, 0:512].rearrange("p (g r) -> p g r", g=2)[:, :, 0 : 128 * (a + 1)], axis=FREE, op=MAX, negate=True).then_inc(s["q_sd"], 1)
src/qwen/plan.py:4:from src.common.layout import ACTS, TAIL, W1, W2
src/qwen/plan.py:6:    weights, end = stack(W2, ("q_wqkv", (128, 16, 512), BF), ("q_wo", (128, 2, 2048), BF), ("q_wgu", (128, 3, 2, 16, 256), BF), ("q_wdown", (128, 6, 2048), BF))
src/qwen/plan.py:16:    recv2, _ = stack(W2, ("q_recv", (128, 2, 2048), BF))
src/qwen/load.py:9:def loads(k):
src/qwen/load.py:16:        for n, name in enumerate(("gate", "up")):
src/qwen/load.py:25:        k.nc.sync.dma_start(out=k.sb("q_cs")[:, :, n, :], in_=k.ins[f"qwen317_{name}"][:, :].rearrange("(a p) c -> p a c", p=128)).then_inc(s, 16)
src/qwen/load.py:27:        k.nc.sync.dma_start(out=k.sb("q_gn")[:, n, :], in_=k.ins[f"qwen317_g_{name}"][:].partition_broadcast(128)).then_inc(s, 16)
src/main.py:28:    spec |= {f"qwen317_w_{n}": (None, ALL) for n in ("q", "k", "v", "gate", "up")}
src/main.py:62:            nc.sync.dma_start(out=out[:, :], in_=src[:, :])
src/schedule.py:14:from src.star import load as s_load
src/schedule.py:79:    consts.loads(k, k.nc.scalar, 0)
src/schedule.py:218:    beit = b_load.loads(k, pid)
src/schedule.py:220:    consts.loads(k, k.nc.sync, 1)
src/schedule.py:221:    consts.loads(k, k.nc.sync, 2)
src/schedule.py:224:    stream.issue(k, q_load.loads(k) + s_load.loads(k), b_load.END)
src/common/stream.py:11:        sp.dma_start(out=out, in_=src).then_inc(k.sem[f"ring{n % RING}"], 16)
src/common/stream.py:12:def landed(k, engine, n):
src/common/consts.py:25:def loads(k, engine, p):
src/common/consts.py:29:        engine.dma_start(out=k.sb(f"vec_rows{p}")[at : at + n, :], in_=src).then_inc(k.sem[f"c_v{p}"], 16)
src/common/layout.py:4:ACTS = W2 + 98_304
src/beit/attn.py:9:    return (s["a_pa"], (u + 1) // 4) if u % 4 == 3 else (s["a_pd"], u + 1 - (u + 1) // 4)
src/beit/attn.py:47:            nc.tensor_reduce(k.sb("b_nmax")[:, u : u + 1], k.bank(2 * (u % 2), 2)[:, 0:640], axis=FREE, op=MAX, negate=True).then_inc(s["a_max"], 1)
src/beit/load.py:8:def loads(k, pid):
src/star/plan.py:3:from src.common.layout import ACTS, W1, W2
src/star/plan.py:7:    recv, end = stack(W2 + 8_192, ("s_recv", (128, 2, 3072), BF), ("s_y2", (128, 2, 3, 128), BF), ("s_t", (128, 2, 256), F32))
src/star/plan.py:8:    assert end <= W2 + 24_576
src/star/plan.py:9:    down, _ = stack(W2 + 24_576, ("s_wdown", (128, 6, 3072), BF))
src/star/load.py:8:def loads(k):
~~~

src/beit/attn.py line 9 gives emptied by u % 4; src/star/plan.py lines 7-9 put s_wdown at W2 + 24_576, where q_wgu begins, and s_t below it; schedule line 224 issues q then s loads together. src/common/stream.py line 11 reuses ring semaphores. Does the issuing order keep two loads of one ring apart once gates are loosened?

~~~text
$ cat -n src/common/stream.py | sed -n '1,30p'
1	from src.common.sems import RING
2	def names():
3	    return [f"ring{n}" for n in range(RING)]
4	def issue(k, loads, first):
5	    sp = k.nc.sync
6	    for n, (out, src, credit) in enumerate(loads, first):
7	        if n >= RING:
8	            sp.wait_ge(k.sem[f"ring{n % RING}"], 16 * (n // RING))
9	        for name, count in credit or ():
10	            sp.wait_ge(k.sem[name], count)
11	        sp.dma_start(out=out, in_=src).then_inc(k.sem[f"ring{n % RING}"], 16)
12	def landed(k, engine, n):
13	    engine.wait_ge(k.sem[f"ring{n % RING}"], 16 * (n // RING + 1))
~~~

Lines 6-11 of src/common/stream.py answer the question: a load waits for the one RING earlier on its semaphore before it is issued, so loosened gates keep ring counts apart. Open are s_wup's own gate in src/star/load.py, the step slice j::FT in the library, and the pool order. Does the changed kernel pass?

## Verdict

1. The change deepens attention to three score slots, zero-pads b_qT, loads weights eight rows per partition, delays pack 0, and moves gates and norm steps.
2. Memory: b_p takes 3840 bytes at ACTS + 40_960, inside b_x1 (4096 bytes) in partitions 0-79; oproj uses b_x1, and the PE runs attention before it (schedule 24-25). The packs go into b_mixT, written at oproj 49 and 79; the wait before those writes is unread, likely on PE work.
3. Bank 7: consts.pe precedes b_ln1.pe (schedule 21-23); fold.bias_pe waits for w_d 4, after the moved copy, before the spin at ln1 71.
4. Attention: scores of u + 3 follow a_exp of u + 1; bank 6 waits for emptied(u - 1) (attn 9), bank 7 for a_mix u, b_p for a_pt u - 2. ACT reaches mix u - 1 at pass u + 1, whose scores were issued at PE pass u - 2, so no cycle.
5. Features 8p + j agree in h, weights, gain and bias.
6. Norm: up units use banks 0 and 1, the norm sums and totals bank 3; f_p order stays; unit 5 stands behind total_pe on the PE, whose stat wait is met by out_dve, which the DVE issues right after unit 3.
7. Loads: q weights lie in W2, apart from beit's stacks; s_wdown waits for m_u 4 and p_in0 16 in pieces 0 and 1, and for m_u 6 and h3_in0 16 in the rest; stream 6-11 separates ring counts.
8. Weightiest and open: s_wup, whose own gate was not read, may have leaned on the h2_in0 gate ahead; j::FT support is unread. Both likely hold.

Forecast: passes.

## The check

~~~text
tile_stack_beit_qwen317_starcoder3.py: 34 modules, 1575 lines
Relative error of output 0 in the simulator: 3.366e-03
Relative error of output 1 in the simulator: 4.785e-03
Relative error of output 2 in the simulator: 5.370e-03
1 passed
~~~

## What the pass rests on

The check printed 1 passed with errors up to 5.370e-03, so the answer passes held, though s_wup's gate stayed unread. The change folds two mix banks into bank 7, so its count a_mix u carries that reuse. Does the check fail when that wait goes back to the older u - 1?

In src/beit/attn.py the PE waits for a_mix u before the value matmul of unit u writes bank 7, so the ACT copy of unit u - 1 has read it. With the older count u - 1, right for two banks, a_exp u + 1 and emptied(u) do not cover that copy: ACT makes it in pass u + 1, after the exponent of u + 1 and, where u % 4 is 3, after its own pT copy. The matmul and the copy should race on bank 7.

~~~diff
--- a/src/beit/attn.py
+++ b/src/beit/attn.py
@@ -26,8 +26,8 @@
         if u + DEPTH < UNITS:
             scores(k, u + DEPTH)
         nc.wait_ge(*emptied(s, u))
-        if u:
-            nc.wait_ge(s["a_mix"], u)
+        if u >= 2:
+            nc.wait_ge(s["a_mix"], u - 1)
         head = u % 2 * 64
         for c in range(TILES):
             mm = nc.matmul(k.bank(7)[:, 0:64], pT[:, u % 2, c * 128 : (c + 1) * 128], v[:, c, head : head + 64], start=c == 0, stop=c == TILES - 1)
~~~

The build should pass and the simulator's race detector should stop with a RaceCondition on PSUM bank 7, between the PE value matmul and the ACT copy into b_mix in src/beit/attn.py.

~~~text
tile_stack_beit_qwen317_starcoder3.py: 34 modules, 1575 lines
E   concourse.bass_interp.WorkerRaceCondition: Worker process crashed during simulation: 1 (exit code 1), 2 (exit code 1), 3 (exit code 1), 4 (exit code 1), 5 (exit code 1), 6 (exit code 1), 7 (exit code 1), 8 (exit code 1)
E   Worker 1 raised bass_rust.PsumBankConflict: PSUM bank conflict (core 0): Activation READ(psum_all) and the earlier PE WRITE(psum_all) both use PSUM bank 7, partitions 0-31, and nothing orders them: the earlier instruction is PE instruction #251 and engine Activation is only synchronized with PE instructions through #237. Two engines may not access one 2048-byte PSUM bank within the same 32-partition quadrant at the same time, reads included and whether or not their bytes overlap (here partitions 0-127 on PE and 0-127 on Activation): the bank is one single-ported RAM per partition and the hardware does not arbitrate. On trn2 the NEFF runs to completion and NRT reports TRAINIUM_NC_ERROR_TYPE_PSUM_COLLISION (NRT_EXEC_COMPLETED_WITH_ERR, code 1004), a colliding read can return corrupted data and a colliding Activation or DVE write is mostly dropped; measured for every pairing of a PE write, an Activation read or write and a DVE read or write in one block, clean across quadrants and across banks. Order the two with a semaphore wait, or put them on different banks. (neuron-cc's schedul
E   Prior Instruction I-654 :  PE Matmult out=[dt.float32@psum_all_set+3584:[[4096, 128], [1, 64]]] in=[dt.bfloat16@timed_kernel/b_v_128_set+576:[[640, 128], [1, 64]], dt.bfloat16@timed_kernel/b_pT_129_set+1152:[[1280, 128], [1, 128]]] start_tensor_calc=False stop_tensor_calc=True tile_size=(128, 128) tile_position=(0, 0)  update:S[a_av]++1 layer=timed_kernel
E   Current Instruction I-2184 : ACT Activation wait:S[a_rec]>=1 out=[dt.bfloat16@timed_kernel/b_mix_130_set:[[640, 128], [1, 64]]] in=[dt.float32@psum_all_set+3584:[[4096, 128], [1, 64]], 0, dt.float32@timed_kernel/b_rec_153_set:[[10, 128], [1, 1]], 0] func=ActivationFunctionType.Copy  update:S[a_mix]++1 layer=timed_kernel
E   Prior WRITE AP: PhysicalAccessPattern(ap=[[4096, 128], [1, 64]], offset=3584, dtype=dt.float32, dynamic_ap_info=None, memref='psum_all', memsetref='psum_all_set', shape_register=None, bass_ap=None)
E   Current READ AP: PhysicalAccessPattern(ap=[[4096, 128], [1, 64]], offset=3584, dtype=dt.float32, dynamic_ap_info=None, memref='psum_all', memsetref='psum_all_set', shape_register=None, bass_ap=None)
E   Prior Instruction Traceback:
E     File "test_sim_stack_beit_qwen317_starcoder3.py", line 1161, in test_tile_stack_beit_qwen317_starcoder3
E       _rtest()
E     File "test_sim_stack_beit_qwen317_starcoder3.py", line 867, in test_tile_stack_beit_qwen317_starcoder3
E       _ret = tile_stack_beit_qwen317_starcoder3_kernel(tc, ins, outs)
E     File "src/main.py:53, in tile_stack_beit_qwen317_starcoder3_kernel
E       schedule__pe(k)
E     File "src/schedule.py:24, in schedule__pe
E       beit_attn__pe(k)
E     File "src/beit/attn.py:33, in beit_attn__pe
E       mm = nc.matmul(k.bank(7)[:, 0:64], pT[:, u % 2, c * 128 : (c + 1) * 128], v[:, c, head : head + 64], start=c == 0, stop=c == beit_config__TILES - 1)
E   Current Instruction Traceback:
E     File "test_sim_stack_beit_qwen317_starcoder3.py", line 1161, in test_tile_stack_beit_qwen317_starcoder3
E       _rtest()
E     File "test_sim_stack_beit_qwen317_starcoder3.py", line 867, in test_tile_stack_beit_qwen317_starcoder3
E       _ret = tile_stack_beit_qwen317_starcoder3_kernel(tc, ins, outs)
E     File "src/main.py:54, in tile_stack_beit_qwen317_starcoder3_kernel
E       schedule__act(k)
E     File "src/schedule.py:82, in schedule__act
E       beit_attn__act(k)
E     File "src/beit/attn.py:77, in beit_attn__act
E       nc.activation(k.sb("b_mix")[:, n // 2, n % 2 * 64 : n % 2 * 64 + 64], k.bank(7)[:, 0:64], common_kit__ACT.Copy,
E   (The other workers' errors are in this exception's `raised`, and on stderr.)
1 failed
~~~

## Why

In src/beit/attn.py the value matmuls of every unit now write one PSUM bank, 7. From unit 1 on, the PE first waits for a_mix u, so ACT has copied unit u - 1 from that bank into b_mix. With a_mix u the check passed. With the count put back to u - 1, and no such wait in unit 1, it failed: PsumBankConflict on bank 7, a PE value matmul the earlier write, the ACT copy of unit 0 into b_mix the unordered read. The runs do not isolate the load gates, the moved packs or the reordered norm steps.

In both passing versions the a_mix count awaited before a value matmul covered the copy of the last unit in the same bank, where there was one: u - 1 with two banks, u with one; u - 1 with one bank failed.

Read before the verdict: src/common/consts.py:1-80, src/beit/ln1.py:1-80, src/beit/plan.py:1-26, src/schedule.py:10-88, src/star/norm.py:1-80, src/common/mlp.py:1-80, src/qwen/mlp.py:1-60, src/common/stream.py:1-30.
